# Will this change to a Trainium2 kernel pass its check?

The kernel runs 3 model parts in a row (bertl, olmo1, exaone) on the 8 cores of one Trainium2 chip. It is written with Tile and Bass and kept as a source tree under src/, which a build step joins into one file. The check builds it, runs it in the instruction-level simulator with the race detector on, and compares the outputs with a reference. The source before the change passes.

## The change

~~~diff
--- a/src/bertl/close.py
+++ b/src/bertl/close.py
@@ -1,21 +1,24 @@
 from src.bertl.config import EPS, VECTORS, group, pieces
 from src.common import rows, shares, vectors
-from src.common.order import after, end
-def run(k, name):
-    nc, t, g = k.nc, k.t, group(name)
-    ve, pe = k.ve[3], k.pe[3]
-    bank, sbank = (k.bank[i] for i in ((0, 1) if name == "A" else (3, 4)))
-    z, y0, tmp = (t[f"b_{n}{name}"] for n in ("z", "y0", "st"))
-    got = [t[f"b_g{p}"] for p in pieces(name)]
+from src.common.order import end
+BANKS = {"A": (0, 1), "B": (3, 4)}
+def add(k, name):
+    nc, t, g, pe = k.nc, k.t, group(name), k.pe[3]
+    bank, got = k.bank[BANKS[name][0]], [t[f"b_g{p}"] for p in pieces(name)]
     with k.section(f"b_close{name}") as ends:
         nc.tensor.matmul(bank[:, 0 : g.width], t["ident"][:], t[f"b_x1{name}"][:], start=True, stop=False, skip_group_check=True)
         vectors.add(k, bank, t[f"b_vec{name}"][:, VECTORS.index("b_down"), :], g.parts, g.width)
         pe.up(shares.add(k, bank, g.tok, range(g.parts), g.width, got, begun=True)[1])
-        after(nc.vector, pe)
+        end(ends, pe, bank, *got, t["ident"], t["sel16"], t[f"b_x1{name}"], t[f"b_vec{name}"], t[f"sel{g.parts}"])
+def norm(k, name):
+    t, g, ve = k.t, group(name), k.ve[3]
+    bank, sbank = (k.bank[i] for i in BANKS[name])
+    z, y0, tmp = (t[f"b_{n}{name}"] for n in ("z", "y0", "st"))
+    with k.section(f"b_norm_m{name}") as ends:
         rowz = bank[:, 0 : g.width]
         mean, rstd = rows.stats(k, rowz, g, tmp[:], sbank, EPS)
         rows.apply(k, y0[:], rowz, mean, rstd, t[f"b_g_m{name}"][:], t[f"b_b_m{name}"][:], z[:])
         end(ends, ve, z, y0, tmp, bank, sbank, t[f"b_g_m{name}"], t[f"b_b_m{name}"], t["eps5"])
-        end(ends, pe, *got, t["ident"], t["sel16"], t[g.mean], t[f"b_x1{name}"], t[f"b_vec{name}"], t[f"sel{g.parts}"])
+        end(ends, k.pe[3], t[g.mean])
         end(ends, k.po[2], t["half"])
 
--- a/src/bertl/ffn.py
+++ b/src/bertl/ffn.py
@@ -1,29 +1,31 @@
-from src.bertl.config import group, pieces
+from src.bertl.config import group
 from src.common import shares
 from src.common.base import ACT, P
 from src.common.order import end
-def up(k, name):
+def up(k, name, half):
     nc, t, g = k.nc, k.t, group(name)
     made, done = k.pe[0], k.ac[0]
-    hid, xg, n, blocks = t[f"b_hid{name}"], t[f"b_xg{name}"], 8 * g.tok, g.width // P
-    tiles = [(q * blocks + b, b * P + q * g.tok) for b in range(blocks) for q in range(g.parts)]
-    with k.section(f"b_up{name}") as ends:
+    hid, xg, blocks = t[f"b_hid{name}"], t[f"b_xg{name}{half}"], g.width // P
+    tiles = [(q * blocks + b, (b * g.parts + q) * 32) for b in range(blocks) for q in range(g.parts)]
+    with k.section(f"b_up{name}{half}") as ends:
         for j in range(4):
+            bank = k.bank[j][:, 0:256]
             for i, (kt, at) in enumerate(tiles):
-                ins = nc.tensor.matmul(k.bank[j][:, 0:n], t["b_wup"][:, kt, j::4], xg[:, :, at : at + g.tok], start=i == 0, stop=i == len(tiles) - 1)
+                ins = nc.tensor.matmul(bank, t["b_wup"][:, kt, j::4], xg[:, :, at : at + 32], start=i == 0, stop=i == len(tiles) - 1)
                 if not i and not j:
                     k.pe[1].up(ins)
             made.up(ins)
             nc.scalar.wait_ge(made.sem, j + 1)
-            done.up(nc.scalar.activation(shares.by_piece(hid[:, j, :], g.tok // 16), shares.by_core(k.bank[j][:, 0:n], g.tok // 16), ACT.Gelu_apprx_tanh, bias=t["b_bup"][:, j : j + 1], scale=1.0))
+            done.up(nc.scalar.activation(shares.by_piece(hid[:, j, 256 * half : 256 * half + 256], 2), shares.by_core(bank, 2), ACT.Gelu_apprx_tanh, bias=t["b_bup"][:, j : j + 1], scale=1.0))
         end(ends, done, hid, t["b_bup"], *k.bank[0:4])
         end(ends, made, xg, t["b_wup"])
 def down(k, name, lo, hi):
-    t, g, jobs = k.t, group(name), []
+    t, jobs = k.t, []
     hid = t[f"b_hid{name}"]
-    for h, p in list(enumerate(pieces(name)))[lo:hi]:
+    for n in range(lo, hi):
+        h, c = n // 2, n % 2 * 512
         xs = [hid[:, j, h * P : h * P + P] for j in range(4)]
-        jobs += [(t[f"b_s{p}"], slice(c, c + 512), xs, [t["b_wdn"][:, j, c : c + 512] for j in range(4)]) for c in (0, 512)]
+        jobs.append((t[f"b_s{name}{h}"], slice(c, c + 512), xs, [t["b_wdn"][:, j, c : c + 512] for j in range(4)]))
     banks = [k.bank[i] for i in ((4, 5, 6, 7) if name == "A" else (3, 4, 7))]
     shares.make(k, f"b_down{name}{lo}", jobs, (t["b_wdn"], hid), banks, by_act=name == "B")
 
--- a/src/bertl/out.py
+++ b/src/bertl/out.py
@@ -40,9 +40,10 @@
         end(ends, k.po[2], t["half"])
 def flip(k, name, g):
     t, ve = k.t, k.ve[3]
-    flips, out = [k.bank[i] for i in BANKS[name][2:]], t[f"b_x1t{name}"]
+    flips, outs = [k.bank[i] for i in BANKS[name][2:]], [t[f"b_x1t{name}{h}"] for h in range(g.tok // 32)]
     with k.section(f"b_flip{name}") as ends:
-        rows.flip(k, out, t[f"b_x1{name}"][:], flips, g.width)
-        end(ends, ve, out, *flips)
+        for out, at in zip(outs, rows.flip(k, outs, t[f"b_x1{name}"][:], flips, g.width)):
+            end(ends, ve, out, at=at)
+        end(ends, ve, *flips)
         end(ends, k.pe[3], t[f"b_x1{name}"], t["ident"])
 
--- a/src/bertl/plan.py
+++ b/src/bertl/plan.py
@@ -29,9 +29,8 @@
             (f"b_st{n}", 98 * KB + (0 if a else 64), (P, 12), F32, "b_out", "o_out"),
             (f"b_y0{n}", 204 * KB + (0 if a else 1024), (P, g.width), BF, "b_close", "o_out"),
         ]
-    for n, at, to in (("A", 94 * KB + 512, 51), ("B", 95 * KB + 512, 59)):
-        width = 512 if n == "A" else 256
-        rows += [(f"b_x1t{n}", at, (P, width), BF, "b_out", "b_up"), (f"b_xg{n}", to * KB, (P, 8, width), BF, "b_out", "b_down")]
+    for i, n in enumerate(("A0", "A1", "B0")):
+        rows += [(f"b_x1t{n}", 94 * KB + 512 * (i + 1), (P, 256), BF, "b_out", "b_up"), (f"b_xg{n}", (51 + 4 * i) * KB, (P, 8, 256), BF, "b_out", "b_down")]
     for i, n in enumerate((*pieces("A"), *pieces("B"))):
         rows += [(f"b_{x}{n}", (at + 2 * i) * KB, (P, 1024), BF, "b_attend", last) for x, at, last in (("s", 69, "o_enter"), ("g", 81, "o_out" if n in pieces("B") else "b_close"))]
     return rows
--- a/src/common/rows.py
+++ b/src/common/rows.py
@@ -38,7 +38,7 @@
         ve.up(nc.vector.tensor_scalar(out, scratch, rstd, None, ALU.mult))
     else:
         ve.up(nc.vector.scalar_tensor_tensor(out, scratch, rstd, bias, ALU.mult, ALU.add))
-def flip(k, out, src, banks, width, step=1):
+def flip(k, outs, src, banks, width, step=1):
     nc, t, ve, pe = k.nc, k.t, k.ve[3], k.pe[3]
     n = width // len(banks)
     after(nc.tensor, ve)
@@ -49,7 +49,14 @@
             block = src[:, b::step] if step > 1 else src[:, b * 128 : b * 128 + 128]
             ins = nc.tensor.transpose(to[:, j * 128 : j * 128 + 128], block, t["ident"][:])
         pe.up(ins)
-    for i, bank in enumerate(banks):
-        nc.vector.wait_ge(pe.sem, pe.n - len(banks) + 1 + i)
-        ve.up(nc.vector.tensor_copy(out[:, i * n : i * n + n], bank[:].bitcast(src.dtype)[:, 0:n]))
+    made = []
+    for j, out in enumerate(outs):
+        for i, bank in enumerate(banks):
+            if not j:
+                nc.vector.wait_ge(pe.sem, pe.n - len(banks) + 1 + i)
+            have = bank[:].bitcast(src.dtype)[:, 0:n].rearrange("p (x h i) -> p h x i", h=len(outs), i=32)[:, j]
+            m = n // len(outs)
+            ve.up(nc.vector.tensor_copy(out[:, i * m : i * m + m].rearrange("p (x i) -> p x i", i=32), have))
+        made.append(ve.n)
+    return made
 
--- a/src/olmo1/attend.py
+++ b/src/olmo1/attend.py
@@ -79,7 +79,7 @@
         soft.expo(1)
         nc.scalar.wait_ge(mixed.sem, 2)
         kept.up(nc.scalar.copy(t["o_r"][:], ro))
-        end(ends, made, t["o_ng"], *(t[f"o_raw{n}"] for n in "qkv"), t["swap"], bank[3])
+        end(ends, made, t["o_ng0"], t["o_ng1"], *(t[f"o_raw{n}"] for n in "qkv"), t["swap"], bank[3])
         end(ends, mixed, t["o_qk0"], t["o_qk1"], t["o_v"], t["o_p"], t["o_pT"], t["o_inv"], t["ident"], t["causal"])
         end(ends, soft.exped, *bank[0:2], t["o_sm"])
         end(ends, soft.copied, bank[4])
@@ -94,7 +94,7 @@
         for v in range(2):
             ins = qkv.values(k, 1, v, k.bank[7])
         made.up(ins)
-        end(ends, made, t["o_ng"], *(t[f"o_raw{n}"] for n in "qkv"), k.bank[5], k.bank[7])
+        end(ends, made, t["o_ng1"], *(t[f"o_raw{n}"] for n in "qkv"), k.bank[5], k.bank[7])
 def second(k):
     nc, t, bank = k.nc, k.t, k.bank
     made, raw, turned = k.pe[3], k.ac[3], k.ve[4]
--- a/src/olmo1/enter.py
+++ b/src/olmo1/enter.py
@@ -15,8 +15,10 @@
 def flip(k):
     t, ve = k.t, k.ve[3]
     with k.section("o_enter_flip") as ends:
-        rows.flip(k, t["o_nt"], t["o_n0"][:], [k.bank[5], k.bank[6]], 512, step=4)
-        end(ends, ve, t["o_nt"], k.bank[5], k.bank[6])
+        outs = [t["o_nt0"], t["o_nt1"]]
+        for out, at in zip(outs, rows.flip(k, outs, t["o_n0"][:], [k.bank[5], k.bank[6]], 512, step=4)):
+            end(ends, ve, out, at=at)
+        end(ends, ve, k.bank[5], k.bank[6])
         end(ends, k.pe[3], t["ident"], t["o_n0"])
 def residual(k):
     nc, t = k.nc, k.t
--- a/src/olmo1/out.py
+++ b/src/olmo1/out.py
@@ -1,7 +1,7 @@
 from src.common import rows, shares, vectors
 from src.common.order import after, end
 from src.olmo1.config import EPS, G
-BANKS = {"A": (0, 1, 2, 5), "B": (6, 4, 7, 5)}
+BANKS = {"A": (0, 1, 2, 4), "B": (6, 4, 7, 5)}
 def project(k, name):
     t, jobs, mix = k.t, [], k.t[f"o_mixT{'AB'.index(name)}"]
     for h in range(2):
@@ -36,7 +36,7 @@
     t, ve = k.t, k.ve[3]
     flips, out = [k.bank[i] for i in BANKS[name][2:]], t[f"o_ht{name}"]
     with k.section(f"o_flip{name}") as ends:
-        rows.flip(k, out, t[f"o_h2{name}"][:], flips, 512, step=4)
+        rows.flip(k, [out], t[f"o_h2{name}"][:], flips, 512, step=4)
         end(ends, ve, out, *flips)
         end(ends, k.pe[3], t[f"o_h2{name}"], t["ident"])
 
--- a/src/olmo1/plan.py
+++ b/src/olmo1/plan.py
@@ -6,8 +6,8 @@
     rows += [(f"o_cs{i}", (9 + i) * KB, (P, 4, P), BF, "start", "o_enter") for i in range(2)]
     rows += [("vec_a", 11 * KB, (P, 4, 4), BF, "start", "b_flip"), ("cols", 205 * KB + 512, (P, 16), F32, "b_flip", "b_down")]
     rows += [("o_cst", 194 * KB, (P, 2, 512), BF, "o_enter", "o_qkv")]
-    rows += [("o_n0", 96 * KB, (P, 512), BF, "b_close", "o_enter"), ("o_nt", 97 * KB, (P, 512), BF, "b_close", "o_enter")]
-    rows += [("o_ng", 175 * KB, (P, 8, 512), BF, "o_enter", "o_qkv")]
+    rows += [("o_n0", 96 * KB, (P, 512), BF, "b_close", "o_enter"), *((f"o_nt{i}", 97 * KB + 512 * i, (P, 256), BF, "b_close", "o_enter") for i in range(2))]
+    rows += [(f"o_ng{i}", (175 + 4 * i) * KB, (P, 8, 256), BF, "o_enter", "o_qkv") for i in range(2)]
     rows += [("o_rope", 77 * KB, (P, 4, 2, 256), BF, "o_qkv", "o_attend")]
     rows += [(f"o_qk{h}", (188 + 2 * h) * KB, (P, 2, 512), BF, "o_qkv", "o_attend") for h in range(2)]
     rows += [("o_v", 192 * KB, (P, 4, 256), BF, "o_qkv", "o_attend")]
--- a/src/olmo1/qkv.py
+++ b/src/olmo1/qkv.py
@@ -1,16 +1,16 @@
 from src.common.base import ACT, ALU, P
 from src.olmo1.config import SCALE
-TILES = [(4 * q + b, b * 128 + q * 64) for b in range(4) for q in range(2)]
+TILES = [(4 * q + b, b * 64 + q * 32) for b in range(4) for q in range(2)]
 def project(k, g, h, bank):
     for i, n in enumerate("qk"):
         for j, (kt, at) in enumerate(TILES):
-            w, x = k.t[f"o_raw{n}"][:, kt, 128 * h : 128 * h + 128], k.t["o_ng"][:, :, at + 32 * g : at + 32 * g + 32]
+            w, x = k.t[f"o_raw{n}"][:, kt, 128 * h : 128 * h + 128], k.t[f"o_ng{g}"][:, :, at : at + 32]
             ins = k.nc.tensor.matmul(bank[:, 256 * i : 256 * i + 256], w, x, start=not i and not j, stop=j == 7, skip_group_check=True)
     return ins
 def values(k, g, v, bank):
     for j, (kt, at) in enumerate(TILES):
         for r in range(4):
-            x = k.t["o_ng"][:, 4 * v + r, at + 32 * g : at + 32 * g + 32]
+            x = k.t[f"o_ng{g}"][:, 4 * v + r, at : at + 32]
             to = bank[32 * r : 32 * r + 32, v * 256 : v * 256 + 256]
             ins = k.nc.tensor.matmul(to, x, k.t["o_rawv"][:, kt, :], start=not v and not j, stop=j == 7, skip_group_check=True)
     return ins
--- a/src/schedule.py
+++ b/src/schedule.py
@@ -35,7 +35,7 @@
     bridge(k, 7, 14)
     b_flip.run(k)
     out, got = ({n: [t[f"b_{x}{p}"] for p in pieces(n)] for n in "AB"} for x in "sg")
-    with meeting(k, [*got["A"], *got["B"], t["b_xgA"], t["b_xgB"]], sems=4) as m:
+    with meeting(k, [*got["A"], *got["B"], *(t[f"b_xg{c}"] for c in ("A0", "A1", "B0"))], sems=5) as m:
         b_attend.run(k)
         b_out.project(k, "A")
         scatter(m, 0, got["A"], out["A"])
@@ -44,93 +44,100 @@
         o_tables.columns(k)
         b_out.spread(k, ("g_a", "b_a"))
         b_out.residual(k)
-        e_loads.past(k, "k", 0, 2, gate=(k.pe[0], 1))
         bridge(k, 5, 8)
         b_out.add(k, "A")
         b_out.norm(k, "A", A)
         b_out.add(k, "B")
         b_out.flip(k, "A", A)
-        gather(m, 2, t["b_xgA"][:], t["b_x1tA"][:])
+        for i in range(2):
+            gather(m, 2 + i, t[f"b_xgA{i}"][:], t[f"b_x1tA{i}"][:])
         b_out.norm(k, "B", B)
         b_out.flip(k, "B", B)
-        gather(m, 3, t["b_xgB"][:], t["b_x1tB"][:])
+        gather(m, 4, t["b_xgB0"][:], t["b_x1tB0"][:])
     b_out.spread(k, ("g_m", "b_m"))
     o_fold.run(k, "q")
     bridge(k, 3, 6)
     o_loads.projections(k, "kv", gate=(k.pe[1], 1))
-    e_loads.past(k, "k", 2, 3)
-    with meeting(k, [*got["A"], *got["B"], t["o_ng"]], sems=4) as m:
-        b_ffn.up(k, "A")
-        for i in (0, 2):
-            b_ffn.down(k, "A", i, i + 2)
-            scatter(m, i // 2, got["A"][i : i + 2], out["A"][i : i + 2])
-        b_ffn.up(k, "B")
-        o_fold.run(k, "k")
+    e_loads.past(k, "k", 0, 3)
+    with meeting(k, [*got["A"], t["o_ng0"], t["o_ng1"]], sems=4) as m:
+        b_ffn.up(k, "A", 0)
+        b_ffn.up(k, "A", 1)
+        for i in range(2):
+            b_ffn.down(k, "A", 4 * i, 4 * i + 4)
+            scatter(m, i, got["A"][2 * i : 2 * i + 2], out["A"][2 * i : 2 * i + 2])
+        b_ffn.up(k, "B", 0)
         o_loads.output(k, gate=(k.pe[3], 1))
-        e_loads.past(k, "k", 3, 4)
-        b_close.run(k, "A")
+        o_loads.hidden(k, "g", (0,))
+        b_close.add(k, "A")
         b_ffn.down(k, "B", 0, 1)
+        b_close.norm(k, "A")
+        b_ffn.down(k, "B", 1, 3)
         o_enter.norm(k)
-        b_ffn.down(k, "B", 1, 2)
+        b_ffn.down(k, "B", 3, 4)
         o_enter.flip(k)
-        gather(m, 3, t["o_ng"][:], t["o_nt"][:])
-        scatter(m, 2, got["B"], out["B"])
+        for i in range(2):
+            gather(m, 2 + i, t[f"o_ng{i}"][:], t[f"o_nt{i}"][:])
+    o_fold.run(k, "k")
     o_fold.run(k, "v")
     o_tables.run(k)
     o_enter.residual(k)
-    bridge(k, 7, 24)
+    bridge(k, 7, 16)
 def olmo1(k):
     t = k.t
     o_loads.gain(k)
-    o_loads.hidden(k, "g", range(6), gate=(k.pe[3], 1))
+    o_loads.hidden(k, "g", range(1, 8), gate=(k.pe[3], 1))
     out, got = ({n: [t[f"o_{x}{n}{h}"] for h in range(2)] for n in "AB"} for x in "sg")
     late = {i: o_attend.Late(k, i) for i in (2, 3)}
-    with meeting(k, [*got["A"], *got["B"], t["o_hgA"]], sems=3) as m:
+    share, late_share = ([t[f"b_{x}{p}"] for p in pieces("B")] for x in "sg")
+    with meeting(k, [*got["A"], *got["B"], t["o_hgA"], *late_share], sems=4) as m:
+        scatter(m, 3, late_share, share)
         o_attend.first(k)
         o_out.project(k, "A")
         scatter(m, 0, got["A"], out["A"])
         o_attend.rest(k)
-        e_keys.run(k, 0, 2)
-        o_attend.second(k)
-        e_keys.run(k, 2, 4)
-        late[2].score()
         o_out.spread(k)
-        o_loads.hidden(k, "g", (6, 7), gate=(k.pe[1], 1))
+        e_keys.run(k, 0, 4)
+        e_loads.past(k, "k", 3, 4, gate=(k.pe[1], 1))
         o_out.add(k, "A")
         o_out.norm(k, "A")
         o_out.flip(k, "A")
         gather(m, 2, t["o_hgA"][:], t["o_htA"][:])
-        late[2].turn()
-        b_close.run(k, "B")
-        e_keys.run(k, 4, 6)
-        late[2].mix()
-        e_keys.run(k, 6, 8)
-        late[3].score()
+        b_close.add(k, "B")
+        b_close.norm(k, "B")
+        o_attend.second(k)
+        e_keys.run(k, 4, 8, by_act=True)
         o_loads.hidden(k, "u", range(8), gate=(k.pe[0], 1))
         o_loads.down(k, 2, 8)
         o_ffn.gates(k, 0, 1)
+        late[2].score()
+        o_ffn.gates(k, 1, 3)
+        late[2].turn()
+        late[3].score()
+        o_ffn.gates(k, 3, 4)
+        late[2].mix()
         late[3].turn()
-        o_ffn.gates(k, 1, 2)
+        o_ffn.gates(k, 4, 5)
         late[3].mix()
-        o_ffn.gates(k, 2, 3)
+        o_ffn.gates(k, 5, 6)
         o_out.project(k, "B")
         scatter(m, 1, got["B"], out["B"])
     y0 = {n: k.nc.dram_tensor(f"y0{n}", [8, 128, g.width], BF) for n, g in GROUPS}
-    o_ffn.gates(k, 3, 7)
+    o_ffn.gates(k, 6, 8)
     e_attend.clear(k)
+    o_ffn.ups(k, 0, 3)
     o_out.add(k, "B")
     o_loads.down(k, 0, 2)
     e_loads.queries(k)
     e_loads.past(k, "v", 0, 4)
     with meeting(k, [t["o_hgB"], *y0.values()]) as m:
-        o_ffn.gates(k, 7, 8)
+        o_ffn.ups(k, 3, 4)
         o_out.norm(k, "B")
-        o_ffn.ups(k, 0, 2)
+        o_ffn.ups(k, 4, 6)
         o_out.flip(k, "B")
         gather(m, 0, t["o_hgB"][:], t["o_htB"][:])
         for i, n in enumerate("AB"):
             gather(m, 1 + i, y0[n][:, :, :], t[f"b_y0{n}"][:])
-        o_ffn.ups(k, 2, 8)
+        o_ffn.ups(k, 6, 8)
     store_y0(k, y0)
 def shares_of(k, name):
     return ([[k.t[f"o_d{x}{name}{h}{i}"] for h in range(2)] for i in range(3)] for x in "sg")
@@ -182,30 +189,31 @@
     e_out.add_norm(k, "a", True)
     o_ffn.gate_up(k, "B", 13, 14)
     e_out.flip(k)
-    o_ffn.gate_up(k, "B", 14, 15)
+    o_ffn.gate_up(k, "B", 14, 16)
     e_ffn.run(k)
-    o_ffn.gate_up(k, "B", 15, 16)
     send, recv = shares_of(k, "B")
     with meeting(k, [*sum(recv, []), t["e_parts1"], t["o_allA"], *(t[f"o_allB{i}"] for i in range(3))], sems=8) as m:
+        o_ffn.down(k, "B", 0)
+        scatter(m, 0, recv[0], send[0])
+        send_rows(k, m, 4)
+        store_rows(k, "A")
+        o_ffn.down(k, "B", 1)
+        scatter(m, 1, recv[1], send[1])
         e_out.partial(k, "m", [f"e_wd{i}" for i in range(4)], "e_hid")
         gather_rows(m, 3, t["e_parts1"][:], t["e_part"][:])
-        send_rows(k, m, 4)
-        store_rows(k, "A")
-        o_ffn.down(k, "B", 0)
-        scatter(m, 0, recv[0], send[0])
-        e_out.total(k, "m", "e_parts1")
-        o_ffn.down(k, "B", 1)
-        scatter(m, 1, recv[1], send[1])
-        e_out.add_norm(k, "m", False)
         o_close.run(k, "B", (0,))
+        send_rows(k, m, 5, 0)
+        store_rows(k, "B", 0)
         o_ffn.down(k, "B", 2)
         scatter(m, 2, recv[2], send[2])
+        o_close.run(k, "B", (1,))
+        send_rows(k, m, 6, 1)
+        store_rows(k, "B", 1)
+        e_out.total(k, "m", "e_parts1")
+        e_out.add_norm(k, "m", False)
+        o_close.run(k, "B", (2,))
+        send_rows(k, m, 7, 2)
         for q in range(4):
             k.stores.put(k.outs[2][:, q * 512 : q * 512 + 512], t["e_xb"][32 * q : 32 * q + 16, :])
-        send_rows(k, m, 5, 0)
-        store_rows(k, "B", 0)
-        for i in (1, 2):
-            o_close.run(k, "B", (i,))
-            send_rows(k, m, 5 + i, i)
-            store_rows(k, "B", i)
+        store_rows(k, "B", 2)
 
~~~

## Review

The diff splits o_ng and o_nt in src/olmo1/plan.py, moves the scatter of B's b_s shares into olmo1's meeting, and moves many sections in src/schedule.py. Which tiles does src/olmo1/plan.py place around the new o_ng0, o_ng1, o_nt0 and o_nt1, and between which sections does each live?

~~~text
$ cat -n src/olmo1/plan.py | sed -n '1,60p'
1	from src.common.arena import KB
2	from src.common.base import BF, F32, P
3	def table():
4	    rows = [(f"o_raw{n}", at * KB, (P, 16, 256), BF, first, "o_qkv") for n, at, first in (("q", 155, "start"), ("k", 139, "b_up"), ("v", 147, "b_up"))]
5	    rows += [("o_fold", 163 * KB, (P, 4, 256), F32, "b_out", "b_down")]
6	    rows += [(f"o_cs{i}", (9 + i) * KB, (P, 4, P), BF, "start", "o_enter") for i in range(2)]
7	    rows += [("vec_a", 11 * KB, (P, 4, 4), BF, "start", "b_flip"), ("cols", 205 * KB + 512, (P, 16), F32, "b_flip", "b_down")]
8	    rows += [("o_cst", 194 * KB, (P, 2, 512), BF, "o_enter", "o_qkv")]
9	    rows += [("o_n0", 96 * KB, (P, 512), BF, "b_close", "o_enter"), ("o_nt", 97 * KB, (P, 512), BF, "b_close", "o_enter")]
10	    rows += [("o_ng", 175 * KB, (P, 8, 512), BF, "o_enter", "o_qkv")]
11	    rows += [("o_rope", 77 * KB, (P, 4, 2, 256), BF, "o_qkv", "o_attend")]
12	    rows += [(f"o_qk{h}", (188 + 2 * h) * KB, (P, 2, 512), BF, "o_qkv", "o_attend") for h in range(2)]
13	    rows += [("o_v", 192 * KB, (P, 4, 256), BF, "o_qkv", "o_attend")]
14	    rows += [("o_p", 184 * KB, (P, 2, 2, 512), BF, "o_attend", "o_attend"), ("o_pT", 163 * KB, (P, 2, 2, 512), BF, "o_attend", "o_attend")]
15	    rows += [(f"o_mixT{i}", (198 + i) * KB, (P, 2, 256), BF, "o_attend", "o_out") for i in range(2)]
16	    rows += [("o_r", 201 * KB, (P, 2, 256), BF, "o_attend", "o_attend")]
17	    rows += [("o_sm", 205 * KB + 704, (P, 2, 4), F32, "o_attend", "o_attend"), ("o_inv", 205 * KB + 736, (P, 2, 2), BF, "o_attend", "o_attend")]
18	    rows += [("o_st0", 205 * KB + 768, (P, 12), F32, "b_close", "o_enter")]
19	    rows += [("o_wo", 131 * KB, (P, 2, 2048), BF, "b_out", "o_out")]
20	    for n, x, at in (("A", "s", (123, 127)), ("A", "g", (107, 111)), ("B", "s", (147, 151)), ("B", "g", (99, 103))):
21	        rows += [(f"o_{x}{n}{h}", at[h] * KB, (P, 2048), BF, "o_attend", "o_out") for h in range(2)]
22	    rows += [(f"o_wg{i}", (35 + 4 * i) * KB, (P, 2, 1024), BF, "o_qkv", "o_upB") for i in range(8)]
23	    rows += [(f"o_wu{i}", (67 + 4 * i) * KB, (P, 2, 1024), BF, "o_ffnA", "o_upB") for i in range(8)]
24	    rows += [(f"o_wd{j}", (99 + 4 * j) * KB, (P, 2048), BF, "o_ffnA", "o_downB") for j in range(8)]
25	    rows += [("o_gm", 183 * KB, (P, 512), BF, "o_attend", "o_out"), ("o_vec", 200 * KB, (4, 512), BF, "o_qkv", "o_out"), ("o_hid", 131 * KB, (P, 8, 256), BF, "o_ffnA", "o_downB")]
26	    rows += [("o_u", 196 * KB, (P, 512), F32, "o_out", "e_keys")]
27	    rows += [("o_sgA", 163 * KB, (P, 8, 256), BF, "o_ffnA", "o_ffnA")]
28	    rows += [("o_sg", 163 * KB, (P, 2, 256), BF, "o_closeA", "o_upB")]
29	    for i, n in enumerate("AB"):
30	        rows += [
31	            (f"o_yd{n}", (202 + i) * KB, (P, 512), BF, "o_enter", "o_out"),
32	            (f"o_x1{n}", (175 + 2 * i) * KB, (P, 512), F32, "o_out", "o_close" + n),
33	            (f"o_h2{n}", (179 + i) * KB, (P, 512), BF, "o_out", "o_ffnA"),
34	            (f"o_ht{n}", (181 + i) * KB, (P, 512), BF, "o_out", "o_ffnA"),
35	            (f"o_hg{n}", (184 if i else 167) * KB, (P, 8, 512), BF, "e_keys" if i else "o_out", "o_upB" if i else "o_ffnA"),
36	            (f"o_st{n}", 205 * KB + 832 + 64 * i, (P, 12), F32, "o_out", "o_out"),
37	        ]
38	    rows += [("o_y1A", 164 * KB, (P, 512), BF, "o_closeA", "end"), ("o_allA", 51 * KB, (P, 8, 512), BF, "o_downB", "end")]
39	    for i in range(3):
40	        rows += [(f"o_allB{i}", (59 + 8 * i) * KB, (P, 8, 512), BF, "o_downB", "end"), (f"o_y1B{i}", (83 + i) * KB, (P, 512), BF, "o_downB", "end")]
41	        for n, first, last in (("A", "o_ffnA", "o_closeA"), ("B", "o_downB", "o_closeB")):
42	            rows += [(f"o_d{x}{n}{h}{i}", (base + 4 * h + (0, 2, 3)[i]) * KB, (P, 512 if i else 1024), BF, first, last) for x, base in (("s", 135), ("g", 143)) for h in range(2)]
43	    return rows
~~~

The table shows o_pT (line 14) and o_sgA (line 27) both starting at 163 KB, each 4 KB per partition, so both fill 163 to 167 KB. The diff sets gates 1 to 4 between late[2].score and late[3].mix. Which columns of o_sgA does each block of gates in src/olmo1/ffn.py write, and on which engine?

~~~text
$ cat -n src/olmo1/ffn.py | sed -n '1,60p'
1	from src.common import shares
2	from src.common.base import ACT, ALU, P
3	from src.common.order import after, end
4	from src.common.shares import by_core, by_piece
5	from src.olmo1.config import PARTS
6	TILES = [(4 * q + b, b * P + q * 32) for b in range(4) for q in range(4)]
7	def project(k, name, n, j, bank):
8	    for i, (kt, at) in enumerate(TILES):
9	        w = k.t[f"o_w{n}{kt // 2}"][:, kt % 2, j * P : (j + 1) * P]
10	        ins = k.nc.tensor.matmul(bank[:, 0:256], w, k.t[f"o_hg{name}"][:, :, at : at + 32], start=i == 0, stop=i == 15)
11	    return ins
12	def gates(k, lo, hi):
13	    nc, t = k.nc, k.t
14	    made, acted = k.pe[0], k.ac[0]
15	    with k.section(f"o_gates{lo}") as ends:
16	        for j in range(lo, hi):
17	            if j >= lo + 4:
18	                nc.tensor.wait_ge(acted.sem, j - lo - 3)
19	            made.up(project(k, "A", "g", j, k.bank[j % 4]))
20	            nc.scalar.wait_ge(made.sem, j - lo + 1)
21	            acted.up(nc.scalar.activation(t["o_sgA"][:, j, :], k.bank[j % 4][:, 0:256], ACT.Silu))
22	        end(ends, made, *(t[f"o_wg{i}"] for i in range(8)), t["o_hgA"])
23	        end(ends, acted, t["o_sgA"], *(k.bank[j % 4] for j in range(lo, min(hi, lo + 4))))
24	def ups(k, lo, hi):
25	    nc, t = k.nc, k.t
26	    made, done = k.pe[0], k.ve[0]
27	    with k.section(f"o_ups{lo}") as ends:
28	        for j in range(lo, hi):
29	            if j >= lo + 4:
30	                nc.tensor.wait_ge(done.sem, j - lo - 3)
31	            made.up(project(k, "A", "u", j, k.bank[j % 4]))
32	            nc.vector.wait_ge(made.sem, j - lo + 1)
33	            done.up(nc.vector.tensor_tensor(by_piece(t["o_hid"][:, j, :], 2), by_core(k.bank[j % 4][:, 0:256], 2), by_core(t["o_sgA"][:, j, :], 2), ALU.mult))
34	        end(ends, made, t["o_hgA"], *(t[f"o_wu{i}"] for i in range(8)))
35	        end(ends, done, t["o_sgA"], t["o_hid"], *(k.bank[j % 4] for j in range(lo, min(hi, lo + 4))))
36	def gate_up(k, name, lo, hi):
37	    nc, t = k.nc, k.t
38	    made = {"g": k.pe[0], "u": k.pe[1]}
39	    acted, done = k.ac[0], k.ve[0]
40	    hid, sg = t["o_hid"], t["o_sg"]
41	    with k.section(f"o_up{name}{lo}") as ends:
42	        used = set()
43	        for u in range(lo, hi):
44	            j, n = u // 2, "gu"[u % 2]
45	            bank, free = k.bank[u % 4], (acted, done)[u % 2]
46	            if u - 4 >= lo:
47	                nc.tensor.wait_ge(free.sem, free.n - 1)
48	            made[n].up(project(k, name, n, j, bank))
49	            used.add((n, u % 4))
50	            if n == "g":
51	                after(nc.scalar, made["g"])
52	                if u - 3 >= lo:
53	                    nc.scalar.wait_ge(done.sem, done.n - 1)
54	                acted.up(nc.scalar.activation(sg[:, j % 2, :], bank[:, 0:256], ACT.Silu))
55	            else:
56	                after(nc.vector, made["u"])
57	                if u > lo:
58	                    after(nc.vector, acted)
59	                done.up(nc.vector.tensor_tensor(by_piece(hid[:, j, :], 2), by_core(bank[:, 0:256], 2), by_core(sg[:, j % 2, :], 2), ALU.mult))
60	        last = made["gu"[(hi - 1) % 2]]
~~~

The overlap of o_pT and o_sgA at 163 KB, seen in src/olmo1/plan.py lines 14 and 27, has a second side. In src/olmo1/attend.py, which parts of o_pT are written and read?

~~~text
$ cat -n src/olmo1/attend.py | sed -n '1,80p'
1	from src.common.base import ACT, ALU, P
2	from src.common.order import after, end
3	from src.common.shares import by_core, by_piece
4	from src.common.softmax import Softmax
5	from src.olmo1 import qkv
6	def score(k, soft, u, i):
7	    nc, t = k.nc, k.t
8	    lo, m = i * P, (i + 1) * P
9	    for h in range(2):
10	        to, qk = soft.head(u, h), t[f"o_qk{h}"]
11	        nc.tensor.matmul(to, qk[:, 0, lo:m], qk[:, 1, 0:m], start=True, stop=False)
12	        ins = nc.tensor.matmul(to[:, lo:m], t["ident"][:], t["causal"][:], start=False, stop=True)
13	    soft.scored.up(ins)
14	def mix(k, soft, u, i, po, count):
15	    if soft:
16	        k.nc.tensor.wait_ge(*soft.copied_at(u))
17	    for h in range(2):
18	        for j in range(i + 1):
19	            ins = k.nc.tensor.matmul(po[:, h, i % 2 * P : i % 2 * P + P], k.t["o_v"][:, j, h * P : (h + 1) * P], k.t["o_pT"][:, i % 2, h, j * P : (j + 1) * P], start=j == 0, stop=j == i, skip_group_check=True)
20	    count.up(ins)
21	def copy(k, soft, u, i):
22	    soft.copy(u, k.t["o_pT"][:, i % 2, :, 0 : (i + 1) * P].rearrange("p h (j c) -> p h j c", c=P))
23	def scale(k, g, po, count):
24	    for h in range(2):
25	        count.up(k.nc.vector.tensor_tensor(by_piece(k.t[f"o_mixT{g}"][:, h, :], 2), by_core(po[:, h, :], 2), by_core(k.t["o_r"][:, h, :], 2), ALU.mult))
26	def first(k):
27	    nc, t, bank = k.nc, k.t, k.bank
28	    scores = [bank[u][:, 0 : 256 * (u + 1)].rearrange("p (h m) -> p h m", h=2) for u in range(2)]
29	    soft = Softmax(k, lambda u: (u + 1) * P, lambda u: scores[u : u + 1], [bank[4], bank[4]], t["o_p"], t["o_sm"], t["o_inv"])
30	    made, mixed = k.pe[3], k.pe[2]
31	    raw, kept = k.ac[3], k.ac[1]
32	    turned, scaled = k.ve[4], k.ve[3]
33	    po, ro = (bank[i][:].rearrange("p (h c) -> p h c", h=2) for i in (6, 2))
34	    with k.section("o_first") as ends:
35	        for h in range(2):
36	            made.up(qkv.project(k, 0, h, bank[h]))
37	        nc.tensor.wait_ge(raw.sem, 3)
38	        made.up(qkv.swap(k, bank[0], 0))
39	        qkv.values(k, 0, 0, bank[2])
40	        nc.tensor.wait_ge(raw.sem, 5)
41	        made.up(qkv.swap(k, bank[1], 1))
42	        made.up(qkv.values(k, 0, 1, bank[2]))
43	        made.up(qkv.project(k, 1, 0, bank[3]))
44	        nc.tensor.wait_ge(turned.sem, 6)
45	        score(k, soft, 0, 0)
46	        score(k, soft, 1, 1)
47	        soft.turn(0)
48	        mix(k, soft, 0, 0, po, mixed)
49	        nc.tensor.wait_ge(*soft.copied_at(0))
50	        soft.turn(1)
51	        nc.tensor.wait_ge(soft.recip.sem, 2)
52	        nc.tensor.wait_ge(raw.sem, 6)
53	        for h in range(2):
54	            for u in range(2):
55	                ins = soft.spread(ro[:, h, u * P : (u + 1) * P], u, h)
56	        mixed.up(ins)
57	        mix(k, soft, 1, 1, po, mixed)
58	        for h in range(2):
59	            nc.vector.wait_ge(raw.sem, 3 + 2 * h)
60	            if h:
61	                after(nc.vector, turned)
62	            qkv.turn(k, 0, h, bank[h], h, turned, (made.sem, 3 + h))
63	        soft.best(0)
64	        soft.best(1)
65	        for u in range(2):
66	            soft.inverse(u)
67	            copy(k, soft, u, u)
68	        nc.vector.wait_ge(kept.sem, 1)
69	        nc.vector.wait_ge(mixed.sem, 3)
70	        scale(k, 0, po, scaled)
71	        raw.up(nc.scalar.activation(t["junk"][:], t["half"][:], ACT.Exp))
72	        end(ends, raw, t["junk"], t["half"])
73	        for h in range(2):
74	            nc.scalar.wait_ge(made.sem, 1 + h)
75	            qkv.keep(k, bank[h], h, raw)
76	        nc.scalar.wait_ge(made.sem, 5)
77	        raw.up(nc.scalar.copy(t["o_v"][:, 0:2, :], bank[2][:].rearrange("p (t c) -> p t c", t=2)))
78	        soft.expo(0)
79	        soft.expo(1)
80	        nc.scalar.wait_ge(mixed.sem, 2)
~~~

Line 21 of src/olmo1/ffn.py writes o_sgA column j, 512 bytes each, on the scalar engine; attend.py lines 19 and 22 use o_pT[i % 2], halves of 2 KB at 163 and 165 KB. So gates 0 to 2 may share bytes with late[2]. The other open hazards are bank clashes, the scatter of B's b_s shares moved into olmo1's meeting, and o_ng reads. What do Late.score, turn and mix do, and on which banks?

~~~text
$ cat -n src/olmo1/attend.py | sed -n '80,159p'
80	        nc.scalar.wait_ge(mixed.sem, 2)
81	        kept.up(nc.scalar.copy(t["o_r"][:], ro))
82	        end(ends, made, t["o_ng"], *(t[f"o_raw{n}"] for n in "qkv"), t["swap"], bank[3])
83	        end(ends, mixed, t["o_qk0"], t["o_qk1"], t["o_v"], t["o_p"], t["o_pT"], t["o_inv"], t["ident"], t["causal"])
84	        end(ends, soft.exped, *bank[0:2], t["o_sm"])
85	        end(ends, soft.copied, bank[4])
86	        end(ends, soft.recip, t["o_sm"])
87	        end(ends, kept, bank[2])
88	        end(ends, turned, t["o_rope"], t["o_cst"])
89	        end(ends, scaled, t["o_mixT0"], t["o_r"], bank[6])
90	def rest(k):
91	    t, made = k.t, k.pe[3]
92	    with k.section("o_rest") as ends:
93	        made.up(qkv.project(k, 1, 1, k.bank[5]))
94	        for v in range(2):
95	            ins = qkv.values(k, 1, v, k.bank[7])
96	        made.up(ins)
97	        end(ends, made, t["o_ng"], *(t[f"o_raw{n}"] for n in "qkv"), k.bank[5], k.bank[7])
98	def second(k):
99	    nc, t, bank = k.nc, k.t, k.bank
100	    made, raw, turned = k.pe[3], k.ac[3], k.ve[4]
101	    with k.section("o_second") as ends:
102	        for h in range(2):
103	            qkv.keep(k, bank[3 + 2 * h], h, raw)
104	            after(nc.tensor, raw)
105	            made.up(qkv.swap(k, bank[3 + 2 * h], h))
106	        raw.up(nc.scalar.copy(t["o_v"][:, 2:4, :], bank[7][:].rearrange("p (t c) -> p t c", t=2)))
107	        for h in range(2):
108	            nc.vector.wait_ge(raw.sem, 2 + 2 * h)
109	            if h:
110	                after(nc.vector, turned)
111	            qkv.turn(k, 1, h, bank[3 + 2 * h], h, turned, (made.sem, 1 + h))
112	        end(ends, made, t["swap"])
113	        end(ends, raw, t["o_v"], bank[7])
114	        end(ends, turned, t["o_rope"], t["o_cst"], t["o_qk0"], t["o_qk1"], bank[3], bank[5])
115	class Late:
116	    def __init__(self, k, i):
117	        self.k, self.i = k, i
118	        self.a, self.b, self.to = ((3, 5, 4), (3, 5, 7))[i - 2]
119	        scores = [k.bank[j][:, 0 : (i + 1) * P].unsqueeze(1) for j in (self.a, self.b)]
120	        self.soft = Softmax(k, lambda u: (i + 1) * P, lambda u: scores, [k.bank[self.to]], k.t["o_p"], k.t["o_sm"], k.t["o_inv"][:, i - 2 : i - 1, :])
121	        self.po, self.ro = (k.bank[j][:].rearrange("p (h c) -> p h c", h=2) for j in (6, 2))
122	    def score(self):
123	        k, t, soft = self.k, self.k.t, self.soft
124	        with k.section(f"o_score{self.i}") as ends:
125	            score(k, soft, 0, self.i)
126	            soft.best(0)
127	            soft.expo(0)
128	            soft.inverse(0)
129	            end(ends, soft.scored, t["o_qk0"], t["o_qk1"], t["ident"], t["causal"])
130	            end(ends, soft.exped, k.bank[self.a], k.bank[self.b], t["o_p"], t["o_sm"])
131	            end(ends, soft.recip, t["o_sm"], t["o_inv"])
132	    def turn(self):
133	        k, t, soft = self.k, self.k.t, self.soft
134	        with k.section(f"o_turn{self.i}") as ends:
135	            soft.turn(0, wait=False)
136	            copy(k, soft, 0, self.i)
137	            end(ends, soft.flipped, t["o_p"], t["ident"])
138	            end(ends, soft.copied, t["o_pT"], k.bank[self.to])
139	    def mix(self):
140	        k, t, nc = self.k, self.k.t, self.k.nc
141	        mixed, kept, scaled = k.pe[2], k.ac[1], k.ve[3]
142	        last = self.i == 3
143	        with k.section(f"o_mix{self.i}") as ends:
144	            if last:
145	                for h in range(2):
146	                    for u in range(2):
147	                        ins = nc.tensor.matmul(self.ro[:, h, u * P : (u + 1) * P], t["o_inv"][:, u, h : h + 1].to_broadcast([P, P]), t["ident"][:], start=True, stop=True, skip_group_check=True)
148	                mixed.up(ins)
149	                nc.scalar.wait_ge(mixed.sem, 1)
150	                kept.up(nc.scalar.copy(t["o_r"][:], self.ro))
151	                end(ends, kept, k.bank[2])
152	                end(ends, mixed, t["o_inv"], t["ident"])
153	            mix(k, None, 0, self.i, self.po, mixed)
154	            end(ends, mixed, t["o_v"], t["o_pT"], k.bank[6])
155	            if last:
156	                nc.vector.wait_ge(kept.sem, 1)
157	                nc.vector.wait_ge(mixed.sem, 2)
158	                scale(k, 1, self.po, scaled)
159	                end(ends, scaled, t["o_mixT1"], t["o_r"], k.bank[6])
~~~

Whether o_sgA and o_pT can be allowed to share 163 to 167 KB depends on how a table row becomes a tile and how its release is ordered, with KB imported from src/common/arena.py. How does src/common/arena.py place tiles and bind the first and last names of a row?

~~~text
$ grep -rnE '.*' src/common/arena.py
1:from src.common.base import BF, F32, P
2:KB = 1024
3:SIZE = 207 * KB
4:class Arena:
5:    def __init__(self, k, stack):
6:        self.k, nc = k, k.nc
7:        stack.enter_context(nc.sbuf_tensor("arena", [P, SIZE // 4], F32))
8:        self.base, self.placed = nc.sbuf_base - SIZE, []
9:        k.bank = [nc.alloc_psum_tensor(f"bank{i}", [P, 512], F32) for i in range(8)]
10:    def place(self, table, life):
11:        for name, at, shape, dtype, first, last in table:
12:            size = (2 if dtype == BF else 4) * _product(shape[1:])
13:            a, b = life.index(first), life.index(last)
14:            assert at % 32 == 0 and at + size <= SIZE and a <= b, name
15:            for other, lo, hi, c, d in self.placed:
16:                assert at >= hi or at + size <= lo or a > d or b < c, f"{name} meets {other}"
17:            self.placed.append((name, at, at + size, a, b))
18:            self.k.t[name] = self.k.nc.alloc_sbuf_tensor_at(name, list(shape), dtype, offset=self.base + at)
19:def _product(shape):
20:    n = 1
21:    for s in shape:
22:        n *= s
23:    return n
~~~

Late.turn (attend.py lines 132 to 138) copies into o_pT and Late.mix (line 153) reads it; arena.py line 16 compares byte ranges and static stage ranges, so it does not see the real order of calls. What does src/common/order.py do in end and after?

~~~text
$ grep -rnE '.*' src/common/order.py
1:from contextlib import contextmanager
2:class Count:
3:    def __init__(self, tc, name):
4:        self.sem, self.n, self.past = tc.alloc_semaphore(name), 0, 0
5:    def up(self, ins, by=1):
6:        ins.then_inc(self.sem, by)
7:        self.n += by
8:        return self.n
9:class Kit:
10:    def __init__(self, tc, ins, outs):
11:        self.tc, self.nc, self.ins, self.outs = tc, tc.nc, ins, outs
12:        for name, n in (("pe", 4), ("ac", 4), ("ve", 5), ("po", 3)):
13:            setattr(self, name, [Count(tc, f"{name}{i}") for i in range(n)])
14:        self.counts = [*self.pe, *self.ac, *self.ve, *self.po]
15:        self.t = {}
16:    @contextmanager
17:    def section(self, name):
18:        for c in self.counts:
19:            c.past, c.n = c.past + c.n, 0
20:        ends, done = [], {}
21:        with self.tc.tile_critical(name=name, done=done):
22:            yield ends
23:            for c in self.counts:
24:                if c.n:
25:                    done[c.sem, c.n] = []
26:            for c, n, tensors in ends:
27:                done.setdefault((c.sem, n), []).extend(x[:] for x in tensors)
28:def end(ends, count, *tensors, at=None):
29:    ends.append((count, count.n if at is None else at, tensors))
30:def after(engine, count):
31:    engine.wait_ge(count.sem, count.n)
~~~

The fixed table placement does not order o_sgA against o_pT, so any order has to be looked for elsewhere. Where is section defined, where is life listed, and which places name o_sgA and o_pT across src/?

~~~text
$ grep -rnE 'def section|LIFE|life|"o_sgA"|"o_pT"|def meeting|def bridge' src
src/olmo1/plan.py:14:    rows += [("o_p", 184 * KB, (P, 2, 2, 512), BF, "o_attend", "o_attend"), ("o_pT", 163 * KB, (P, 2, 2, 512), BF, "o_attend", "o_attend")]
src/olmo1/plan.py:27:    rows += [("o_sgA", 163 * KB, (P, 8, 256), BF, "o_ffnA", "o_ffnA")]
src/olmo1/ffn.py:21:            acted.up(nc.scalar.activation(t["o_sgA"][:, j, :], k.bank[j % 4][:, 0:256], ACT.Silu))
src/olmo1/ffn.py:23:        end(ends, acted, t["o_sgA"], *(k.bank[j % 4] for j in range(lo, min(hi, lo + 4))))
src/olmo1/ffn.py:33:            done.up(nc.vector.tensor_tensor(by_piece(t["o_hid"][:, j, :], 2), by_core(k.bank[j % 4][:, 0:256], 2), by_core(t["o_sgA"][:, j, :], 2), ALU.mult))
src/olmo1/ffn.py:35:        end(ends, done, t["o_sgA"], t["o_hid"], *(k.bank[j % 4] for j in range(lo, min(hi, lo + 4))))
src/olmo1/attend.py:19:            ins = k.nc.tensor.matmul(po[:, h, i % 2 * P : i % 2 * P + P], k.t["o_v"][:, j, h * P : (h + 1) * P], k.t["o_pT"][:, i % 2, h, j * P : (j + 1) * P], start=j == 0, stop=j == i, skip_group_check=True)
src/olmo1/attend.py:22:    soft.copy(u, k.t["o_pT"][:, i % 2, :, 0 : (i + 1) * P].rearrange("p h (j c) -> p h j c", c=P))
src/olmo1/attend.py:83:        end(ends, mixed, t["o_qk0"], t["o_qk1"], t["o_v"], t["o_p"], t["o_pT"], t["o_inv"], t["ident"], t["causal"])
src/olmo1/attend.py:138:            end(ends, soft.copied, t["o_pT"], k.bank[self.to])
src/olmo1/attend.py:154:            end(ends, mixed, t["o_v"], t["o_pT"], k.bank[6])
src/schedule.py:14:LIFE = ["start", "b_flip", "b_qkv", "b_attend", "b_out", "b_up", "b_down", "b_close", "o_enter", "o_qkv", "o_attend", "o_out", "e_keys"]
src/schedule.py:15:LIFE += ["o_ffnA", "o_closeA", "e_qkv", "e_attend", "e_flip", "e_mix", "e_out", "e_norm", "e_ffn", "e_close", "o_upB", "o_downB", "o_closeB", "end"]
src/schedule.py:18:        arena.place(table, LIFE)
src/common/warm.py:9:def bridge(k, bank, n):
src/common/arena.py:10:    def place(self, table, life):
src/common/arena.py:13:            a, b = life.index(first), life.index(last)
src/common/order.py:17:    def section(self, name):
src/common/exchange.py:4:def meeting(k, recvs, stream=None, sems=None):
~~~

order.py lines 17 to 27 wrap a section in tile_critical with its ended tensors, and the grep shows o_sgA used in src/olmo1/ffn.py and o_pT in src/olmo1/attend.py. What in lib/concourse handles alloc_sbuf_tensor_at overlaps, stale or unwritten reads, and a read of bytes another tensor wrote?

~~~text
$ grep -rnE 'uninit|stale|alloc_sbuf_tensor_at|clobber|last_writer|overwritten|owner' lib/concourse
(library or docs, not printed)
~~~

The diff keeps banks (3, 4) for B in b_close and moves it ahead of o_attend.second, while attend.py line 43 leaves a projection in bank[3] that line 103 reads. Do docs say how overlapping tensors are treated by the race detector, by Tile's dependency tracking, and by the simulator when a read meets another tensor's bytes?

~~~text
$ grep -rnE 'overlap|alias|uninit|unwritten|another tensor|stale' docs
(library or docs, not printed)
~~~

The greps pointed to docs/trainium-docs/programming-models/02-tile.md line 154 on aliases placed by alloc_sbuf_tensor_at, and to check_uninitialized_reads in timeline_sim.py. They did not show what a read of bytes now another tensor's does. What does 02-tile.md say about aliases, ordering at section edges and a read of an overwritten alias?

~~~text
$ cat -n docs/trainium-docs/programming-models/02-tile.md | sed -n '138,180p'
(library or docs, not printed)
~~~

The earlier lib/concourse grep was cut at 40 of 152 lines. Do the interpreter or race detector stubs flag a read through a tensor whose bytes a different tensor has overwritten, beyond unwritten memory?

~~~text
$ grep -rnE '[Rr]ead.*(another|other|different) (tensor|allocation|tile)|alias.*(read|overw)|written through|[Uu]ninitialized read|stale_read|StaleRead|reads.*freed' lib/concourse
(library or docs, not printed)
~~~

The stub bass_interp_rust.pyi lines 461 and 462 describe a check, on by default, that raises if a tensor is read where its bytes are unwritten or the latest write to them went through another tensor. By 02-tile.md line 154, on tile_critical sections with done=, tensors that alloc_sbuf_tensor_at puts on shared bytes under different names are aliases. At a section's entry and exit, and in code that is in no section, Tile orders their accesses as it does overlapping accesses to one tensor, even where the bytes differ. The moved share scatter is still open: how does src/common/exchange.py order scatter and gather in a meeting?

~~~text
$ grep -rnE '.*' src/common/exchange.py
1:from contextlib import contextmanager
2:from src.common.base import GROUP
3:@contextmanager
4:def meeting(k, recvs, stream=None, sems=None):
5:    with k.tc.collective(replica_groups=GROUP, shared_outs=[r[:] for r in recvs], sems=sems or len(recvs), stream=stream) as cc:
6:        yield cc
7:def scatter(cc, i, recvs, sends):
8:    n = 0
9:    for recv, send in zip(recvs, sends):
10:        n += cc.remote_dma_broadcast_einops(recv[:], send[:], remote_sem=cc.sems[i], rearrange="R (S i) f -> S (R i) f", sizes={"i": 16})
11:    cc.wait_inc(cc.sems[i], n, acquire=[recv[:] for recv in recvs])
12:def gather(cc, i, recv, send):
13:    to = "S p R f" if recv.shape[1] == 8 else "S R p f"
14:    n = cc.remote_dma_broadcast_einops(recv, send, remote_sem=cc.sems[i], repeat="R p f -> " + to)
15:    cc.wait_inc(cc.sems[i], n, acquire=[recv])
16:def gather_rows(cc, i, recv, send):
17:    n = 0
18:    for q in range(4):
19:        n += cc.remote_dma_broadcast_einops(recv[:, q, :], send[32 * q : 32 * q + 16, :], remote_sem=cc.sems[i], repeat="R i f -> S (R i) f")
20:    cc.wait_inc(cc.sems[i], n, acquire=[recv])
~~~

Exchange.py lines 7 to 15 show a transfer and a wait on its own semaphore index, with no proof against a block; that stays open. The decided hazard is on o_pT and o_sgA. Column 3 of o_sgA occupies bytes 1536 to 2048 above 163 KB, and o_pT[0, 1] for i = 2 occupies 1024 to 1792. Does the run raise at that read?

## Verdict

1. The change moves late[2] and late[3] in src/schedule.py between gates 0 to 5.
2. src/olmo1/plan.py lines 14 and 27 place o_pT and o_sgA at 163 KB. Their stages, o_attend and o_ffnA, do not overlap, so arena.py line 16 accepts them.
3. o_pT[0] fills bytes 0 to 2048, o_pT[1] 2048 to 4096; o_sgA column j fills 512j to 512j + 512 (ffn.py line 21). Before, late[2].mix preceded all gates, and only gates 0 and 1 came before late[3].mix, ending at 1024, below o_pT[1].
4. Now late[2].turn overwrites columns of gates 0 to 2. Then gates(3, 4) writes 1536 to 2048, and late[2].mix reads head 1 at 1024 to 1792 (attend.py line 19). gates(4, 5) likewise hits o_pT[1] before late[3].mix. Tile orders accesses to these aliases at the edges of the sections, so this is likely no race; the simulator's check of reads, on by default, raises on another tensor's bytes.
5. Bank 3: attend.py line 43 leaves a projection there for second (line 103). b_close.add for B, bank 3, now comes first: same tensor, so wrong values without a raise.
6. b_s for B likely lies at 77 to 81 KB, where o_rope (plan.py line 11) lies; its scatter now follows o_tables.run. Likely a bad read too, writer of o_rope not read.
7. Open: whether the meeting with the moved scatter can block. The certain bad read weighs most.

Forecast: bad read.

## The check

~~~text
tile_stack_bertl_olmo1_exaone.py: 41 modules, 1795 lines
E   concourse.bass_interp.WorkerFailure: Worker process crashed during simulation: 1 (exit code 1), 2 (exit code 1), 3 (exit code 1), 4 (exit code 1), 5 (exit code 1), 6 (exit code 1), 7 (exit code 1), 8 (exit code 1)
E   Worker 1 raised RuntimeError: Attempt to read data for sbuf tensor timed_kernel/o_pT_198 (id: 111) accessed memory that's potentially conflicting with
E     - timed_kernel/o_sgA_242 (debug: Some(OpDebugInfo(OpDebugInfoData { op_name: None, tensorizer_id: None, filename: Some("tile_stack_bertl_olmo1_exaone.py"), lineno: Some(32), bass_funcname: Some("common_arena__Arena.place"), kernel_name: Some("test_tile_stack_bertl_olmo1_exaone:timed_kernel"), 
E    [len(self.mem_ids) = 258]
E   caused by RuntimeError: in instruction I-2569: OpDebugInfo(OpDebugInfoData { op_name: None, tensorizer_id: None, filename: Some("tile_stack_bertl_olmo1_exaone.py"), lineno: Some(1135), bass_funcname: Some("olmo1_attend__mix"), kernel_name: Some("test_tile_stack_bertl_olmo1_exaone:timed_kernel"), 
E   (The other workers' errors are in this exception's `raised`, and on stderr.)
1 failed
~~~

## Finding the cause

The check confirmed the forecast of a bad read: o_pT was read in mix of src/olmo1/attend.py while o_sgA lay on its bytes. In what order does src/schedule.py, now changed, call late, gates, second and b_close in olmo1?

~~~text
$ cat -n src/schedule.py | sed -n '64,143p'
64	        b_ffn.up(k, "A", 1)
65	        for i in range(2):
66	            b_ffn.down(k, "A", 4 * i, 4 * i + 4)
67	            scatter(m, i, got["A"][2 * i : 2 * i + 2], out["A"][2 * i : 2 * i + 2])
68	        b_ffn.up(k, "B", 0)
69	        o_loads.output(k, gate=(k.pe[3], 1))
70	        o_loads.hidden(k, "g", (0,))
71	        b_close.add(k, "A")
72	        b_ffn.down(k, "B", 0, 1)
73	        b_close.norm(k, "A")
74	        b_ffn.down(k, "B", 1, 3)
75	        o_enter.norm(k)
76	        b_ffn.down(k, "B", 3, 4)
77	        o_enter.flip(k)
78	        for i in range(2):
79	            gather(m, 2 + i, t[f"o_ng{i}"][:], t[f"o_nt{i}"][:])
80	    o_fold.run(k, "k")
81	    o_fold.run(k, "v")
82	    o_tables.run(k)
83	    o_enter.residual(k)
84	    bridge(k, 7, 16)
85	def olmo1(k):
86	    t = k.t
87	    o_loads.gain(k)
88	    o_loads.hidden(k, "g", range(1, 8), gate=(k.pe[3], 1))
89	    out, got = ({n: [t[f"o_{x}{n}{h}"] for h in range(2)] for n in "AB"} for x in "sg")
90	    late = {i: o_attend.Late(k, i) for i in (2, 3)}
91	    share, late_share = ([t[f"b_{x}{p}"] for p in pieces("B")] for x in "sg")
92	    with meeting(k, [*got["A"], *got["B"], t["o_hgA"], *late_share], sems=4) as m:
93	        scatter(m, 3, late_share, share)
94	        o_attend.first(k)
95	        o_out.project(k, "A")
96	        scatter(m, 0, got["A"], out["A"])
97	        o_attend.rest(k)
98	        o_out.spread(k)
99	        e_keys.run(k, 0, 4)
100	        e_loads.past(k, "k", 3, 4, gate=(k.pe[1], 1))
101	        o_out.add(k, "A")
102	        o_out.norm(k, "A")
103	        o_out.flip(k, "A")
104	        gather(m, 2, t["o_hgA"][:], t["o_htA"][:])
105	        b_close.add(k, "B")
106	        b_close.norm(k, "B")
107	        o_attend.second(k)
108	        e_keys.run(k, 4, 8, by_act=True)
109	        o_loads.hidden(k, "u", range(8), gate=(k.pe[0], 1))
110	        o_loads.down(k, 2, 8)
111	        o_ffn.gates(k, 0, 1)
112	        late[2].score()
113	        o_ffn.gates(k, 1, 3)
114	        late[2].turn()
115	        late[3].score()
116	        o_ffn.gates(k, 3, 4)
117	        late[2].mix()
118	        late[3].turn()
119	        o_ffn.gates(k, 4, 5)
120	        late[3].mix()
121	        o_ffn.gates(k, 5, 6)
122	        o_out.project(k, "B")
123	        scatter(m, 1, got["B"], out["B"])
124	    y0 = {n: k.nc.dram_tensor(f"y0{n}", [8, 128, g.width], BF) for n, g in GROUPS}
125	    o_ffn.gates(k, 6, 8)
126	    e_attend.clear(k)
127	    o_ffn.ups(k, 0, 3)
128	    o_out.add(k, "B")
129	    o_loads.down(k, 0, 2)
130	    e_loads.queries(k)
131	    e_loads.past(k, "v", 0, 4)
132	    with meeting(k, [t["o_hgB"], *y0.values()]) as m:
133	        o_ffn.ups(k, 3, 4)
134	        o_out.norm(k, "B")
135	        o_ffn.ups(k, 4, 6)
136	        o_out.flip(k, "B")
137	        gather(m, 0, t["o_hgB"][:], t["o_htB"][:])
138	        for i, n in enumerate("AB"):
139	            gather(m, 1 + i, y0[n][:, :, :], t[f"b_y0{n}"][:])
140	        o_ffn.ups(k, 6, 8)
141	    store_y0(k, y0)
142	def shares_of(k, name):
143	    return ([[k.t[f"o_d{x}{name}{h}{i}"] for h in range(2)] for i in range(3)] for x in "sg")
~~~

A separate place for the late o_pT would take 4 KB per partition that is free during the Late steps and clear of o_sgA. Which tiles does src/bertl/plan.py place, and between which stages do they live?

~~~text
$ grep -rnE 'KB|rows|for |at\b' src/bertl/plan.py
2:from src.common.arena import KB
5:    rows = [(f"b_x{i}", (99 + 2 * i) * KB, (P, 1024), BF, "start", "b_flip") for i in range(6)]
6:    rows += [(f"b_xt{b}", (111 + 6 * b) * KB, (P, 8, 384), BF, "b_flip", "b_attend") for b in range(2)]
7:    rows += [(f"b_w{n}", (123 + 2 * i) * KB, (P, 8, P), BF, "start", "b_attend") for i, n in enumerate("qkv")]
8:    for b in range(2):
9:        rows += [(f"b_{n}t{b}", 129 * KB + 768 * (2 * i + b), (P, 384), BF, "b_qkv", "b_attend") for i, n in enumerate("qk")]
10:        rows += [(f"b_v{b}", 132 * KB + 768 * b, (P, 3, P), BF, "b_qkv", "b_attend")]
11:        rows += [(f"b_r{b}", 145 * KB + 512 + 768 * b, (P, 384), BF, "b_attend", "b_attend")]
12:        rows += [(f"b_pT{b}", 136 * KB + 512 + 4608 * b, (P, 2, 3, 384), BF, "b_attend", "b_attend")]
13:    rows += [("b_p", 133 * KB + 512, (P, 2, 2, 384), BF, "b_attend", "b_attend"), ("b_sm", 192 * KB + 512, (P, 2, 4), F32, "b_attend", "b_attend"), ("b_inv", 192 * KB + 544, (P, 6, 2), BF, "b_attend", "b_attend")]
14:    rows += [("b_wo", 147 * KB, (P, 1024), BF, "start", "b_out")]
15:    for i, n in enumerate(SPREAD):
16:        rows += [(f"b_{n}A", (183 + i) * KB, (P, 512), BF, "b_attend", "b_close"), (f"b_{n}B", 15 * KB + 512 * i, (P, 256), BF, "b_attend", "o_out")]
17:    rows += [("b_vecA", 3 * KB, (2, 6, 512), BF, "start", "b_close"), ("b_vecB", 12 * KB, (4, 6, 256), BF, "start", "o_out")]
18:    rows += [("b_xo", 189 * KB, (96, 1024), BF, "start", "b_out")]
19:    rows += [(f"b_b{n}", 192 * KB + 32 * i, (P, 4 if n == "up" else 1), F32, "start", "b_down") for i, n in enumerate(("q", "k", "up"))]
20:    rows += [("b_bv", 192 * KB + 256, (P, P), BF, "start", "b_attend")]
21:    rows += [("b_mixT", 199 * KB + 512, (P, 6, P), BF, "b_attend", "b_out")]
22:    rows += [("b_wup", 35 * KB, (P, 8, 512), BF, "start", "b_down"), ("b_wdn", 43 * KB, (P, 4, 1024), BF, "start", "o_enter")]
23:    for n, g in GROUPS:
25:        rows += [
26:            (f"b_z{n}", (195 if a else 17) * KB, (P, g.width), F32, "b_out", "b_close" if a else "o_out"),
27:            (f"b_hid{n}", (63 if a else 67) * KB, (P, 4, 8 * g.tok), BF, "b_up", "b_down" if a else "o_enter"),
28:            (f"b_x1{n}", 93 * KB + (0 if a else 1024), (P, g.width), BF, "b_out", "o_out"),
29:            (f"b_st{n}", 98 * KB + (0 if a else 64), (P, 12), F32, "b_out", "o_out"),
30:            (f"b_y0{n}", 204 * KB + (0 if a else 1024), (P, g.width), BF, "b_close", "o_out"),
32:    for i, n in enumerate(("A0", "A1", "B0")):
33:        rows += [(f"b_x1t{n}", 94 * KB + 512 * (i + 1), (P, 256), BF, "b_out", "b_up"), (f"b_xg{n}", (51 + 4 * i) * KB, (P, 8, 256), BF, "b_out", "b_down")]
34:    for i, n in enumerate((*pieces("A"), *pieces("B"))):
35:        rows += [(f"b_{x}{n}", (at + 2 * i) * KB, (P, 1024), BF, "b_attend", last) for x, at, last in (("s", 69, "o_enter"), ("g", 81, "o_out" if n in pieces("B") else "b_close"))]
36:    return rows
~~~

The 4 KB per partition must be free during the Late steps on the side of the third model and the common tiles too. Which files hold tables with KB offsets and what do they place?

~~~text
$ grep -rnE KB src
src/olmo1/plan.py:1:from src.common.arena import KB
src/olmo1/plan.py:4:    rows = [(f"o_raw{n}", at * KB, (P, 16, 256), BF, first, "o_qkv") for n, at, first in (("q", 155, "start"), ("k", 139, "b_up"), ("v", 147, "b_up"))]
src/olmo1/plan.py:5:    rows += [("o_fold", 163 * KB, (P, 4, 256), F32, "b_out", "b_down")]
src/olmo1/plan.py:6:    rows += [(f"o_cs{i}", (9 + i) * KB, (P, 4, P), BF, "start", "o_enter") for i in range(2)]
src/olmo1/plan.py:7:    rows += [("vec_a", 11 * KB, (P, 4, 4), BF, "start", "b_flip"), ("cols", 205 * KB + 512, (P, 16), F32, "b_flip", "b_down")]
src/olmo1/plan.py:8:    rows += [("o_cst", 194 * KB, (P, 2, 512), BF, "o_enter", "o_qkv")]
src/olmo1/plan.py:9:    rows += [("o_n0", 96 * KB, (P, 512), BF, "b_close", "o_enter"), *((f"o_nt{i}", 97 * KB + 512 * i, (P, 256), BF, "b_close", "o_enter") for i in range(2))]
src/olmo1/plan.py:10:    rows += [(f"o_ng{i}", (175 + 4 * i) * KB, (P, 8, 256), BF, "o_enter", "o_qkv") for i in range(2)]
src/olmo1/plan.py:11:    rows += [("o_rope", 77 * KB, (P, 4, 2, 256), BF, "o_qkv", "o_attend")]
src/olmo1/plan.py:12:    rows += [(f"o_qk{h}", (188 + 2 * h) * KB, (P, 2, 512), BF, "o_qkv", "o_attend") for h in range(2)]
src/olmo1/plan.py:13:    rows += [("o_v", 192 * KB, (P, 4, 256), BF, "o_qkv", "o_attend")]
src/olmo1/plan.py:14:    rows += [("o_p", 184 * KB, (P, 2, 2, 512), BF, "o_attend", "o_attend"), ("o_pT", 163 * KB, (P, 2, 2, 512), BF, "o_attend", "o_attend")]
src/olmo1/plan.py:15:    rows += [(f"o_mixT{i}", (198 + i) * KB, (P, 2, 256), BF, "o_attend", "o_out") for i in range(2)]
src/olmo1/plan.py:16:    rows += [("o_r", 201 * KB, (P, 2, 256), BF, "o_attend", "o_attend")]
src/olmo1/plan.py:17:    rows += [("o_sm", 205 * KB + 704, (P, 2, 4), F32, "o_attend", "o_attend"), ("o_inv", 205 * KB + 736, (P, 2, 2), BF, "o_attend", "o_attend")]
src/olmo1/plan.py:18:    rows += [("o_st0", 205 * KB + 768, (P, 12), F32, "b_close", "o_enter")]
src/olmo1/plan.py:19:    rows += [("o_wo", 131 * KB, (P, 2, 2048), BF, "b_out", "o_out")]
src/olmo1/plan.py:21:        rows += [(f"o_{x}{n}{h}", at[h] * KB, (P, 2048), BF, "o_attend", "o_out") for h in range(2)]
src/olmo1/plan.py:22:    rows += [(f"o_wg{i}", (35 + 4 * i) * KB, (P, 2, 1024), BF, "o_qkv", "o_upB") for i in range(8)]
src/olmo1/plan.py:23:    rows += [(f"o_wu{i}", (67 + 4 * i) * KB, (P, 2, 1024), BF, "o_ffnA", "o_upB") for i in range(8)]
src/olmo1/plan.py:24:    rows += [(f"o_wd{j}", (99 + 4 * j) * KB, (P, 2048), BF, "o_ffnA", "o_downB") for j in range(8)]
src/olmo1/plan.py:25:    rows += [("o_gm", 183 * KB, (P, 512), BF, "o_attend", "o_out"), ("o_vec", 200 * KB, (4, 512), BF, "o_qkv", "o_out"), ("o_hid", 131 * KB, (P, 8, 256), BF, "o_ffnA", "o_downB")]
src/olmo1/plan.py:26:    rows += [("o_u", 196 * KB, (P, 512), F32, "o_out", "e_keys")]
src/olmo1/plan.py:27:    rows += [("o_sgA", 163 * KB, (P, 8, 256), BF, "o_ffnA", "o_ffnA")]
src/olmo1/plan.py:28:    rows += [("o_sg", 163 * KB, (P, 2, 256), BF, "o_closeA", "o_upB")]
src/olmo1/plan.py:31:            (f"o_yd{n}", (202 + i) * KB, (P, 512), BF, "o_enter", "o_out"),
src/olmo1/plan.py:32:            (f"o_x1{n}", (175 + 2 * i) * KB, (P, 512), F32, "o_out", "o_close" + n),
src/olmo1/plan.py:33:            (f"o_h2{n}", (179 + i) * KB, (P, 512), BF, "o_out", "o_ffnA"),
src/olmo1/plan.py:34:            (f"o_ht{n}", (181 + i) * KB, (P, 512), BF, "o_out", "o_ffnA"),
src/olmo1/plan.py:35:            (f"o_hg{n}", (184 if i else 167) * KB, (P, 8, 512), BF, "e_keys" if i else "o_out", "o_upB" if i else "o_ffnA"),
src/olmo1/plan.py:36:            (f"o_st{n}", 205 * KB + 832 + 64 * i, (P, 12), F32, "o_out", "o_out"),
src/olmo1/plan.py:38:    rows += [("o_y1A", 164 * KB, (P, 512), BF, "o_closeA", "end"), ("o_allA", 51 * KB, (P, 8, 512), BF, "o_downB", "end")]
src/olmo1/plan.py:40:        rows += [(f"o_allB{i}", (59 + 8 * i) * KB, (P, 8, 512), BF, "o_downB", "end"), (f"o_y1B{i}", (83 + i) * KB, (P, 512), BF, "o_downB", "end")]
src/olmo1/plan.py:42:            rows += [(f"o_d{x}{n}{h}{i}", (base + 4 * h + (0, 2, 3)[i]) * KB, (P, 512 if i else 1024), BF, first, last) for x, base in (("s", 135), ("g", 143)) for h in range(2)]
src/bertl/plan.py:2:from src.common.arena import KB
src/bertl/plan.py:5:    rows = [(f"b_x{i}", (99 + 2 * i) * KB, (P, 1024), BF, "start", "b_flip") for i in range(6)]
src/bertl/plan.py:6:    rows += [(f"b_xt{b}", (111 + 6 * b) * KB, (P, 8, 384), BF, "b_flip", "b_attend") for b in range(2)]
src/bertl/plan.py:7:    rows += [(f"b_w{n}", (123 + 2 * i) * KB, (P, 8, P), BF, "start", "b_attend") for i, n in enumerate("qkv")]
src/bertl/plan.py:9:        rows += [(f"b_{n}t{b}", 129 * KB + 768 * (2 * i + b), (P, 384), BF, "b_qkv", "b_attend") for i, n in enumerate("qk")]
src/bertl/plan.py:10:        rows += [(f"b_v{b}", 132 * KB + 768 * b, (P, 3, P), BF, "b_qkv", "b_attend")]
(81 lines in all)
~~~

Lines 107 to 121 of src/schedule.py show gates 1 to 4 between the Late steps, and second at 107 behind b_close at 105 and 106, which use bank 3. The last grep was cut at 40 of 81 lines. Which tiles of the third model lie between 135 and 175 KB and elsewhere?

~~~text
$ grep -rnE 'KB|for .* in .*:' src/exaone/plan.py
1:from src.common.arena import KB
4:    rows = [("e_g", 2048, (P, 64), BF, "start", "b_flip"), ("e_cs", 2176, (P, 2, 32), BF, "start", "b_flip"), ("e_tab", 206 * KB + 512, (P, 2, 64), F32, "start", "e_qkv")]
5:    rows += [(f"e_kp{i}", (19 + 4 * i) * KB, (P, 4, 8, 64), BF, "b_up", "e_keys") for i in range(4)]
6:    rows += [(f"e_kT{i}", (3 + 4 * i) * KB, (P, 4, 512), BF, "e_keys", "e_attend") for i in range(4)]
7:    rows += [(f"e_vp{i}", (19 + 4 * i) * KB, (P, 4, 8, 64), BF, "o_ffnA", "e_mix") for i in range(4)]
8:    rows += [(f"e_w{n}", at * KB, (P, 16, m), BF, "o_ffnA", "e_qkv") for n, at, m in (("q", 151, 256), ("k", 159, 64), ("v", 161, 64))]
9:    rows += [(f"e_wo{i}", (192 + 4 * i) * KB, (P, 2048), BF, "o_ffnA", "e_out") for i in range(2)]
10:    rows += [("e_wg", 135 * KB, (P, 16, 512), BF, "e_qkv", "e_ffn"), *((f"e_wu{i}", (151 + 4 * i if i < 3 else 19) * KB, (P, 4, 512), BF, "e_attend" if i < 3 else "e_out", "e_ffn") for i in range(4))]
11:    rows += [(f"e_wd{i}", (3 + 4 * i) * KB, (P, 2048), BF, "e_flip", "e_close") for i in range(4)]
12:    rows += [("e_xr", 167 * KB, (P, 4, 512), BF, "o_closeA", "e_qkv"), ("e_parts0", 171 * KB, (P, 4, 512), BF, "o_closeA", "e_norm"), ("e_parts1", 167 * KB, (P, 4, 512), BF, "e_ffn", "e_close")]
13:    rows += [("e_x1", 175 * KB, (P, 512), F32, "e_qkv", "e_close"), ("e_y", 179 * KB, (P, 512), F32, "e_out", "e_close"), ("e_part", 181 * KB, (P, 512), BF, "e_out", "e_close")]
14:    rows += [(f"e_g{n}", (182 + i) * KB, (P, 512), BF, "o_closeA", "e_close") for i, n in enumerate("am")]
15:    rows += [("e_qb", 200 * KB, (P, 16, 32), BF, "o_ffnA", "e_attend"), ("e_xT", 201 * KB, (P, 17, 16), BF, "o_ffnA", "e_qkv")]
16:    rows += [("e_mT", 201 * KB + 544, (P, 2, 32), BF, "o_ffnA", "e_out"), ("e_hid", 201 * KB + 672, (P, 4, 32), BF, "o_ffnA", "e_close")]
17:    rows += [("e_kn", 201 * KB + 928, (P, 16), BF, "e_attend", "e_attend"), ("e_rs", 201 * KB + 960, (P, 2), F32, "e_qkv", "e_qkv")]
18:    rows += [("e_u", 202 * KB, (P, 2, 64), F32, "e_qkv", "e_qkv"), ("e_v", 202 * KB + 512, (P, 2, 64), F32, "e_qkv", "e_qkv"), ("e_qd", 203 * KB, (P, 2, 2, 64), BF, "e_qkv", "e_attend")]
19:    rows += [("e_vn", 203 * KB + 512, (16, 64), BF, "e_qkv", "e_mix"), ("e_sm", 203 * KB + 640, (P, 8), F32, "e_attend", "e_mix"), ("e_pnm", 203 * KB + 672, (P, 16), BF, "e_attend", "e_flip")]
20:    rows += [("e_pn", 203 * KB + 704, (16, P), BF, "e_flip", "e_mix"), *((f"e_p{i}", (204 - 39 * i) * KB, (P, 4, P), BF, "e_attend", "e_flip") for i in range(2))]
21:    rows += [("e_pT", 179 * KB, (P, 2, 4, P), BF, "e_flip", "e_mix"), ("e_m", 181 * KB, (P, 256), BF, "e_mix", "e_mix")]
22:    rows += [("e_xb", 165 * KB, (P, 512), BF, "e_out", "e_close"), ("e_x1h", 166 * KB, (P, 256), BF, "e_norm", "e_ffn")]
23:    rows += [("e_sg", 166 * KB + 512, (P, 4, 16), BF, "e_ffn", "e_ffn"), ("e_ss", 166 * KB + 640, (P, 2), F32, "e_out", "e_close")]
~~~

Bank 3 is written by b_close for B before second reads it, and a change of banks has to fit those of e_keys and of the o_out steps. Does src/schedule.py name the banks that the sections outside olmo1's attention use?

~~~text
$ grep -rnE 'k\.bank|BANKS|def run|^import|^from src' src/schedule.py
1:from src.bertl import attend as b_attend, close as b_close, ffn as b_ffn, flip as b_flip, loads as b_loads, out as b_out
2:from src.bertl import plan as b_plan
3:from src.bertl.config import A, B, GROUPS, pieces
4:from src.common import consts
5:from src.common.base import BF
6:from src.common.exchange import gather, gather_rows, meeting, scatter
7:from src.common.first import Stores
8:from src.common.warm import bridge
9:from src.exaone import attend as e_attend, ffn as e_ffn, keys as e_keys, loads as e_loads, out as e_out
10:from src.exaone import plan as e_plan, qkv as e_qkv
11:from src.olmo1 import attend as o_attend, close as o_close, enter as o_enter, ffn as o_ffn, fold as o_fold, loads as o_loads, out as o_out
12:from src.olmo1 import plan as o_plan, qkv as o_qkv, tables as o_tables
13:from src.olmo1.config import PARTS
19:def run(k):
~~~

The third model's table gives e_wq 151 to 159 KB only from o_ffnA, and o_rawq ends at o_qkv, so 155 to 159 KB looks free for the late steps. Which banks does e_keys.run use between rest and second?

~~~text
$ cat -n src/exaone/keys.py | sed -n '1,50p'
1	from src.common.base import BF, P
2	from src.common.order import end
3	def run(k, lo, hi, by_act=False):
4	    nc, t = k.nc, k.t
5	    flipped, by_ve, by_ac, freed = k.pe[0], k.ve[0], k.ac[0], {}
6	    banks = [k.bank[i] for i in (1, 2, 4, 0)]
7	    with k.section(f"e_keys{lo}") as ends:
8	        for u in range(lo, hi):
9	            bank = banks[u % 4][:].bitcast(BF)
10	            if u >= lo + 4:
11	                nc.tensor.wait_ge(*freed[u - 4])
12	            for i in range(8):
13	                src = t[f"e_kp{u // 2}"][:, 2 * (u % 2) + i // 4, 2 * (i % 4) : 2 * (i % 4) + 2, :].rearrange("p c e -> p (c e)")
14	                ins = nc.tensor.transpose(bank[:, i * P : (i + 1) * P], src, t["ident"][:])
15	            made = flipped.up(ins)
16	            out = t[f"e_kT{u // 2}"][:, 2 * (u % 2) : 2 * (u % 2) + 2, :].rearrange("p b s -> p (b s)")
17	            engine, copy, by = (nc.scalar, nc.scalar.copy, by_ac) if by_act or u % 2 else (nc.vector, nc.vector.tensor_copy, by_ve)
18	            engine.wait_ge(flipped.sem, made)
19	            freed[u] = by.sem, by.up(copy(out, bank))
20	            end(ends, by, t[f"e_kT{u // 2}"], banks[u % 4])
21	            end(ends, flipped, t[f"e_kp{u // 2}"])
22	        end(ends, flipped, t["ident"])
~~~

The o_out steps also run between rest and second: which banks do spread, add, norm and flip in src/olmo1/out.py write for A, and does any of them write bank 3, 5 or 7?

~~~text
$ cat -n src/olmo1/out.py | sed -n '1,45p'
1	from src.common import rows, shares, vectors
2	from src.common.order import after, end
3	from src.olmo1.config import EPS, G
4	BANKS = {"A": (0, 1, 2, 4), "B": (6, 4, 7, 5)}
5	def project(k, name):
6	    t, jobs, mix = k.t, [], k.t[f"o_mixT{'AB'.index(name)}"]
7	    for h in range(2):
8	        xs = [mix[:, i, h * 128 : h * 128 + 128] for i in range(2)]
9	        jobs += [(t[f"o_s{name}{h}"], slice(c, c + 512), xs, [t["o_wo"][:, i, c : c + 512] for i in range(2)]) for c in range(0, 2048, 512)]
10	    banks = [k.bank[i] for i in ((0, 1, 2, 4) if name == "A" else (3, 4, 5, 7))]
11	    shares.make(k, f"o_project{name}", jobs, (mix, t["o_wo"]), banks)
12	def add(k, name):
13	    nc, t, made = k.nc, k.t, k.pe[1]
14	    bank, got = k.bank[BANKS[name][0]], [t[f"o_g{name}{h}"] for h in range(2)]
15	    with k.section(f"o_add{name}") as ends:
16	        nc.tensor.matmul(bank[:], t["ident"][:], t[f"o_yd{name}"][:], start=True, stop=False, skip_group_check=True)
17	        made.up(shares.add(k, bank, G.tok, range(4), G.width, got, begun=True)[1])
18	        end(ends, made, bank, t["ident"], t["sel16"], t[f"o_yd{name}"], *got)
19	def spread(k):
20	    vectors.spread(k, "o_spread", [(k.t["o_gm"], k.t["o_vec"], k.t["o_vec"][:], G.parts)], (7,))
21	def norm(k, name):
22	    nc, t = k.nc, k.t
23	    ve, kept = k.ve[3], k.ac[3]
24	    bank, sbank = (k.bank[i] for i in BANKS[name][:2])
25	    x1, h2, tmp = (t[f"o_{n}{name}"] for n in ("x1", "h2", "st"))
26	    with k.section(f"o_norm{name}") as ends:
27	        mean, rstd = rows.stats(k, bank[:], G, tmp[:], sbank, EPS)
28	        rows.apply(k, h2[:], bank[:], mean, rstd, t["o_gm"][:], None, t["o_u"][:])
29	        after(nc.scalar, ve)
30	        kept.up(nc.scalar.copy(x1[:], bank[:]))
31	        end(ends, ve, h2, tmp, sbank, t["o_u"], t["o_gm"], t["eps6"])
32	        end(ends, kept, x1, bank)
33	        end(ends, k.pe[3], t["mean4"])
34	        end(ends, k.po[2], t["half"])
35	def flip(k, name):
36	    t, ve = k.t, k.ve[3]
37	    flips, out = [k.bank[i] for i in BANKS[name][2:]], t[f"o_ht{name}"]
38	    with k.section(f"o_flip{name}") as ends:
39	        rows.flip(k, [out], t[f"o_h2{name}"][:], flips, 512, step=4)
40	        end(ends, ve, out, *flips)
41	        end(ends, k.pe[3], t[f"o_h2{name}"], t["ident"])
~~~

A new placement at 155 KB must miss the common tables too, and the cut grep did not list them. Which tiles does src/common place and where?

~~~text
$ grep -rnE 'KB|o_pT|k\.bank\[' src/common
src/common/warm.py:11:        k.pe[2].up(fill(k, k.bank[bank], n))
src/common/warm.py:12:        end(ends, k.pe[2], k.bank[bank], k.t["zero"])
src/common/arena.py:2:KB = 1024
src/common/arena.py:3:SIZE = 207 * KB
src/common/vectors.py:9:            bank, width = k.bank[banks[i % len(banks)]], dst.shape[1]
src/common/vectors.py:17:        end(ends, done, *(k.bank[b] for b in banks[: len(jobs)]))
~~~

E_keys runs on banks 0, 1, 2 and 4, which miss 3, 5 and 7. Line 20 of src/olmo1/out.py spreads into bank 7, where rest (attend.py line 95) leaves values for second; b_close for B writes bank 3. The src/common grep shows no placed tile. Do a separate late o_pT and free banks make the check pass?

The message names a read of o_pT in mix on bytes of o_sgA. src/olmo1/plan.py lines 14 and 27 put both at 163 KB. In src/schedule.py line 116, gates(3, 4) writes bytes 1536 to 2048 of o_sgA, and line 117, late[2].mix, reads head 1 of o_pT[0] at 1024 to 1792; the change moved late[2].mix behind those gates. Late.turn also overwrites stored gate columns. The same move put second at line 107, behind spread at line 98, which writes bank 7, and b_close for B, which writes bank 3. Both banks still hold results of first and rest that second reads, so wrong values would likely follow. The patch gives Late its own o_pT1 at 155 KB, free after rest has read o_rawq, and moves spread and b_close for B to bank 6.

~~~diff
--- a/src/bertl/close.py
+++ b/src/bertl/close.py
@@ -1,7 +1,7 @@
 from src.bertl.config import EPS, VECTORS, group, pieces
 from src.common import rows, shares, vectors
 from src.common.order import end
-BANKS = {"A": (0, 1), "B": (3, 4)}
+BANKS = {"A": (0, 1), "B": (6, 4)}
 def add(k, name):
     nc, t, g, pe = k.nc, k.t, group(name), k.pe[3]
     bank, got = k.bank[BANKS[name][0]], [t[f"b_g{p}"] for p in pieces(name)]
--- a/src/olmo1/attend.py
+++ b/src/olmo1/attend.py
@@ -16,10 +16,10 @@
         k.nc.tensor.wait_ge(*soft.copied_at(u))
     for h in range(2):
         for j in range(i + 1):
-            ins = k.nc.tensor.matmul(po[:, h, i % 2 * P : i % 2 * P + P], k.t["o_v"][:, j, h * P : (h + 1) * P], k.t["o_pT"][:, i % 2, h, j * P : (j + 1) * P], start=j == 0, stop=j == i, skip_group_check=True)
+            ins = k.nc.tensor.matmul(po[:, h, i % 2 * P : i % 2 * P + P], k.t["o_v"][:, j, h * P : (h + 1) * P], k.t[f"o_pT{i // 2}"][:, i % 2, h, j * P : (j + 1) * P], start=j == 0, stop=j == i, skip_group_check=True)
     count.up(ins)
 def copy(k, soft, u, i):
-    soft.copy(u, k.t["o_pT"][:, i % 2, :, 0 : (i + 1) * P].rearrange("p h (j c) -> p h j c", c=P))
+    soft.copy(u, k.t[f"o_pT{i // 2}"][:, i % 2, :, 0 : (i + 1) * P].rearrange("p h (j c) -> p h j c", c=P))
 def scale(k, g, po, count):
     for h in range(2):
         count.up(k.nc.vector.tensor_tensor(by_piece(k.t[f"o_mixT{g}"][:, h, :], 2), by_core(po[:, h, :], 2), by_core(k.t["o_r"][:, h, :], 2), ALU.mult))
@@ -80,7 +80,7 @@
         nc.scalar.wait_ge(mixed.sem, 2)
         kept.up(nc.scalar.copy(t["o_r"][:], ro))
         end(ends, made, t["o_ng0"], t["o_ng1"], *(t[f"o_raw{n}"] for n in "qkv"), t["swap"], bank[3])
-        end(ends, mixed, t["o_qk0"], t["o_qk1"], t["o_v"], t["o_p"], t["o_pT"], t["o_inv"], t["ident"], t["causal"])
+        end(ends, mixed, t["o_qk0"], t["o_qk1"], t["o_v"], t["o_p"], t["o_pT0"], t["o_inv"], t["ident"], t["causal"])
         end(ends, soft.exped, *bank[0:2], t["o_sm"])
         end(ends, soft.copied, bank[4])
         end(ends, soft.recip, t["o_sm"])
@@ -135,7 +135,7 @@
             soft.turn(0, wait=False)
             copy(k, soft, 0, self.i)
             end(ends, soft.flipped, t["o_p"], t["ident"])
-            end(ends, soft.copied, t["o_pT"], k.bank[self.to])
+            end(ends, soft.copied, t["o_pT1"], k.bank[self.to])
     def mix(self):
         k, t, nc = self.k, self.k.t, self.k.nc
         mixed, kept, scaled = k.pe[2], k.ac[1], k.ve[3]
@@ -151,7 +151,7 @@
                 end(ends, kept, k.bank[2])
                 end(ends, mixed, t["o_inv"], t["ident"])
             mix(k, None, 0, self.i, self.po, mixed)
-            end(ends, mixed, t["o_v"], t["o_pT"], k.bank[6])
+            end(ends, mixed, t["o_v"], t["o_pT1"], k.bank[6])
             if last:
                 nc.vector.wait_ge(kept.sem, 1)
                 nc.vector.wait_ge(mixed.sem, 2)
--- a/src/olmo1/out.py
+++ b/src/olmo1/out.py
@@ -17,7 +17,7 @@
         made.up(shares.add(k, bank, G.tok, range(4), G.width, got, begun=True)[1])
         end(ends, made, bank, t["ident"], t["sel16"], t[f"o_yd{name}"], *got)
 def spread(k):
-    vectors.spread(k, "o_spread", [(k.t["o_gm"], k.t["o_vec"], k.t["o_vec"][:], G.parts)], (7,))
+    vectors.spread(k, "o_spread", [(k.t["o_gm"], k.t["o_vec"], k.t["o_vec"][:], G.parts)], (6,))
 def norm(k, name):
     nc, t = k.nc, k.t
     ve, kept = k.ve[3], k.ac[3]
--- a/src/olmo1/plan.py
+++ b/src/olmo1/plan.py
@@ -11,7 +11,7 @@
     rows += [("o_rope", 77 * KB, (P, 4, 2, 256), BF, "o_qkv", "o_attend")]
     rows += [(f"o_qk{h}", (188 + 2 * h) * KB, (P, 2, 512), BF, "o_qkv", "o_attend") for h in range(2)]
     rows += [("o_v", 192 * KB, (P, 4, 256), BF, "o_qkv", "o_attend")]
-    rows += [("o_p", 184 * KB, (P, 2, 2, 512), BF, "o_attend", "o_attend"), ("o_pT", 163 * KB, (P, 2, 2, 512), BF, "o_attend", "o_attend")]
+    rows += [("o_p", 184 * KB, (P, 2, 2, 512), BF, "o_attend", "o_attend"), *((f"o_pT{i}", at * KB, (P, 2, 2, 512), BF, "o_attend", "o_attend") for i, at in enumerate((163, 155)))]
     rows += [(f"o_mixT{i}", (198 + i) * KB, (P, 2, 256), BF, "o_attend", "o_out") for i in range(2)]
     rows += [("o_r", 201 * KB, (P, 2, 256), BF, "o_attend", "o_attend")]
     rows += [("o_sm", 205 * KB + 704, (P, 2, 4), F32, "o_attend", "o_attend"), ("o_inv", 205 * KB + 736, (P, 2, 2), BF, "o_attend", "o_attend")]
~~~

The bad read of o_pT should be gone, since late steps and gates now use separate bytes, and second should read banks 3, 5 and 7 intact. The check likely passes; a further clash in a later stage, which the first run never reached, remains possible.

~~~text
tile_stack_bertl_olmo1_exaone.py: 41 modules, 1795 lines
Relative error of output 0 in the simulator: 3.572e-03
Relative error of output 1 in the simulator: 6.363e-03
Relative error of output 2 in the simulator: 9.200e-03
1 passed
~~~

The fix was run again with one part left out at a time (lines of the changed kernel):
- src/bertl/close.py:4: needed; without it: E   AssertionError: relative error 1.809072e-01 > 2e-2 in output 1
- src/olmo1/attend.py:19: needed; without it: E   KeyError: 'o_pT'
- src/olmo1/attend.py:22: needed; without it: E   KeyError: 'o_pT'
- src/olmo1/attend.py:83: needed; without it: E   KeyError: 'o_pT'
- src/olmo1/attend.py:138: needed; without it: E   KeyError: 'o_pT'
- src/olmo1/attend.py:154: needed; without it: E   KeyError: 'o_pT'
- src/olmo1/out.py:20: needed; without it: E   AssertionError: relative error 4.437585e-01 > 2e-2 in output 1
- src/olmo1/plan.py:14: needed; without it: E   KeyError: 'o_pT0'

## Why

In src/schedule.py the change put gates(3, 4) between late[2].turn and late[2].mix, while src/olmo1/plan.py kept o_pT and o_sgA both at 163 KB. By the printed offsets, that gate overwrites bytes that late[2].mix reads. The run raised in mix, on o_pT against o_sgA; its message does not name the Late step. The change also put spread (bank 7) and b_close for B (bank 3) ahead of second, which still had to read both banks. With one bank edit left out, output 1 had a relative error of 0.44 (spread) or 0.18 (b_close). The new place was not isolated: its left-out lines ended in KeyError.

In these runs, Late's transposed values and the values second reads from banks 3 and 7 held where nothing else was written on their bytes before their last read, and failed where the reordering put such a write.

Read before the verdict: src/olmo1/plan.py:1-60, src/olmo1/ffn.py:1-60, src/olmo1/attend.py:1-80, src/olmo1/attend.py:80-159, docs/trainium-docs/programming-models/02-tile.md:138-180.
